# Will this change to a Trainium2 kernel pass its check?

The kernel runs 3 model parts in a row (cnx2, whispe, mpt1b) on the 8 cores of one Trainium2 chip. It is written with Tile and Bass and kept as a source tree under src/, which a build step joins into one file. The check builds it, runs it in the instruction-level simulator with the race detector on, and compares the outputs with a reference. The source before the change passes.

## The change

~~~diff
--- a/src/cnx2/plan.py
+++ b/src/cnx2/plan.py
@@ -3,7 +3,7 @@
 from concourse.expressions_rust import smax, smin
 from src.cnx2.config import C, F, G, HALO, HID, OWN, ROWS, T, TAPS
 from src.common import columns, rows
-from src.common.state import BF, F32, P, spread
+from src.common.state import BF, F32, P, spread, whole
 TAP_VECTORS = ("cnx2_taps0",)
 VECTORS = ("cnx2_g_a0", "cnx2_b_a0", "cnx2_b_up0", "cnx2_grn0")
 def plan(p):
@@ -36,21 +36,24 @@
     p.add("c_yt", [P, C], BF, "attn", "oproj")
 def front_loads(k):
     first = smin(smax(k.pid * OWN - HALO, 0), T - ROWS)
-    k.stream.load(k.t("c_x")[:], k.ins["cnx2_x"][bass.ds(first, ROWS), :])
     shift = np.array([[3.0]] + [[0.0]] * 6 + [[-3.0]], np.float32)
     table = k.nc.inline_tensor(shift, name="cnx2_shift")
-    k.stream.load(k.t("c_shift")[:], spread(table[bass.ds(k.pid, 1), :], [P, 1]))
+    return [
+        whole(k, "c_x", k.ins["cnx2_x"][bass.ds(first, ROWS), :]),
+        whole(k, "c_shift", spread(table[bass.ds(k.pid, 1), :], [P, 1])),
+    ]
 def up_loads(k):
-    k.stream.load(k.t("c_wup")[:], k.ins["cnx2_w_up0"][:, :].rearrange("(g p) f -> p g f", p=P))
+    return [whole(k, "c_wup", k.ins["cnx2_w_up0"][:, :].rearrange("(g p) f -> p g f", p=P))]
 def scale_loads(k):
-    k.stream.load(k.t("c_ls")[:], spread(k.ins["cnx2_ls0"][:].unsqueeze(0), [P, C]))
-    k.stream.load(k.t("c_lrow")[:], k.ins["cnx2_b_down0"][:].unsqueeze(0))
+    return [
+        whole(k, "c_ls", spread(k.ins["cnx2_ls0"][:].unsqueeze(0), [P, C])),
+        whole(k, "c_lrow", k.ins["cnx2_b_down0"][:].unsqueeze(0)),
+    ]
 def down_loads(k):
-    k.stream.load(k.t("c_wdn")[:], k.ins["cnx2_w_down0"][:, :].rearrange("(f p) c -> p f c", p=P))
+    return [whole(k, "c_wdn", k.ins["cnx2_w_down0"][:, :].rearrange("(f p) c -> p f c", p=P))]
 def residual_loads(k):
-    x = k.ins["cnx2_x"]
-    for at, i in enumerate((4, 5, 4, 5, 0, 1, 2, 3)):
-        k.stream.load(k.t("c_xr")[16 * at : 16 * at + 16, :], x[bass.ds(k.pid * 16 + 128 * i, 16), :])
+    x, r = k.ins["cnx2_x"], k.t("c_xr")
+    return [[(r, r[16 * at : 16 * at + 16, :], x[bass.ds(k.pid * 16 + 128 * i, 16), :]) for at, i in enumerate((4, 5, 4, 5, 0, 1, 2, 3))]]
 def views(k, names):
     v = [k.ins[n] for n in names]
     return [x[:].rearrange("(n p) -> n p", p=P) if len(x.shape) == 1 else x[:, :].rearrange("j (g p) -> (j g) p", p=P) for x in v]
--- a/src/cnx2/up.py
+++ b/src/cnx2/up.py
@@ -9,8 +9,7 @@
         tiles = [(2 * wave + a, n, k.bank(4 * wave + 2 * a + n, [P, N], F32, "up")) for a in range(2) for n in range(2)]
         for chunk in range(2):
             if wave == 0 and chunk == 1:
-                k.stream.after(last)
-                window()
+                window(last)
             for f, n, ps in tiles:
                 for i in range(4):
                     g = 4 * chunk + i
--- a/src/common/columns.py
+++ b/src/common/columns.py
@@ -3,11 +3,15 @@
     p.add(f"{name}_rows", [rows, P], BF, "start", "norm0")
     p.add(f"{name}_b", [P, rows], BF, "start", last)
     p.add(f"{name}_f", [P, rows], F32, "start", last)
+def copies(k, name, vectors):
+    rows, at, out = k.t(f"{name}_rows"), 0, []
+    for v in vectors:
+        out.append((rows, rows[at : at + v.shape[0], :], v))
+        at += v.shape[0]
+    return out
 def load(k, name, vectors, engine):
-    rows, at = k.t(f"{name}_rows"), 0
-    for v in vectors:
-        engine.dma_start(rows[at : at + v.shape[0], :], v)
-        at += v.shape[0]
+    for _, out, src in copies(k, name, vectors):
+        engine.dma_start(out, src)
 def turn(k, name, vectors, bank):
     rows = k.t(f"{name}_rows")
     total = sum(v.shape[0] for v in vectors)
--- a/src/common/consts.py
+++ b/src/common/consts.py
@@ -1,6 +1,6 @@
 import numpy as np
 from concourse import bass, mybir
-from src.common.state import BF, F32, P
+from src.common.state import BF, F32, P, whole
 EQ = mybir.AluOpType.is_equal
 def plan(p):
     p.add("ident", [P, P], BF, "start", "end")
@@ -43,12 +43,14 @@
         for j in range(8):
             b[r, 8 * r + j, j] = 1
     return q.reshape(P, 4, 64), h.reshape(P, 2, 8), b
-def load(k):
+def loads(k):
     q, h, b = pick_tables()
     both = np.concatenate([q.reshape(P, 256), h.reshape(P, 16)], axis=1)
-    k.stream.load(k.t("pick_f")[:], k.nc.inline_tensor(both, name="pick_table")[:, :])
     table = k.nc.inline_tensor(b, name="pick_b_table")
-    k.stream.load(k.t("pick_b")[:], table[bass.ds(k.pid, 1), :, :].rearrange("o b j -> (o b) j"))
+    return [
+        whole(k, "pick_f", k.nc.inline_tensor(both, name="pick_table")[:, :]),
+        whole(k, "pick_b", table[bass.ds(k.pid, 1), :, :].rearrange("o b j -> (o b) j")),
+    ]
 def cast(k):
     k.dve.tensor_copy(k.t("pick_q")[:].rearrange("p i n -> p (i n)"), k.t("pick_f")[:, :256])
     k.dve.tensor_copy(k.t("pick_h")[:].rearrange("p h j -> p (h j)"), k.t("pick_f")[:, 256:])
--- a/src/common/filler.py
+++ /dev/null
@@ -1,11 +0,0 @@
-class Filler:
-    def __init__(self):
-        self.steps = []
-    def add(self, *steps):
-        self.steps += steps
-    def take(self, n=1):
-        for _ in range(min(n, len(self.steps))):
-            self.steps.pop(0)()
-    def rest(self):
-        self.take(len(self.steps))
-
--- a/src/common/state.py
+++ b/src/common/state.py
@@ -15,6 +15,9 @@
         return self.arena.get(name)
     def bank(self, first, shape, dtype=F32, name="ps"):
         return self.arena.bank(first, shape, dtype, name)
+def whole(k, name, src):
+    t = k.t(name)
+    return [(t, t[:], src)]
 def spread(ap, shape):
     return ap.broadcast_to(list(shape))
 
--- a/src/common/stream.py
+++ b/src/common/stream.py
@@ -1,14 +1,21 @@
 from concourse import mybir
 SYNC = mybir.DependencyInfo(mybir.DependencyClass.Sync, mybir.DependencyReason.DATA)
+RING = 32
+PER_COPY = 16
 class Stream:
     def __init__(self, k):
-        self.k, self.gate = k, None
-    def after(self, instruction):
-        self.gate = instruction
-    def load(self, tile, src):
-        d = self.k.sp.dma_start(tile, src)
-        if self.gate is not None:
-            self.k.tc.add_manual_dep(d.ins, self.gate.ins.name, SYNC, reason="window of the stream")
-            self.gate = None
-        return d
+        self.k, self.turn = k, 0
+        self.ring = [k.tc.alloc_semaphore(f"stream_{i}") for i in range(RING)]
+    def window(self, name, entries, after=None):
+        done = {}
+        with self.k.tc.tile_critical(name=f"stream_{name}", done=done) as section:
+            if after is not None:
+                self.k.tc.add_manual_dep(section, after.ins.name, SYNC, reason="window of the stream")
+            for copies in entries:
+                sem = self.ring[self.turn % RING]
+                self.turn += 1
+                for _, out, src in copies:
+                    self.k.sp.dma_start(out, src).then_inc(sem, PER_COPY)
+                tiles = list({id(t): t for t, _, _ in copies}.values())
+                done[(sem, PER_COPY * len(copies))] = tiles
 
--- a/src/mpt1b/plan.py
+++ b/src/mpt1b/plan.py
@@ -1,18 +1,18 @@
 from src.common import columns
-from src.common.state import BF, F32, P
+from src.common.state import BF, F32, P, whole
 from src.mpt1b.config import B, CHUNKS, COLS, E, G, HPC, PAIRS, PAST, RUN
 VECTORS = ("mpt1b_g_a",)
 ROWS = 2 * G
 def plan(p):
-    p.add("m_wraw", [P, 2 * G, 3, COLS], BF, "attn", "norm3")
-    p.add("m_w", [P, G, 3, COLS], BF, "oproj", "qkv3")
-    p.add("m_wtmp", [P, 3, COLS], F32, "oproj", "norm3")
-    p.add("m_wo", [P, 2 * G, COLS], BF, "ffn", "oproj3")
+    p.add("m_wraw", [P, 2 * G, 3, COLS], BF, "down", "qkv")
+    p.add("m_w", [P, G, 3, COLS], BF, "turn", "qkv3")
+    p.add("m_wtmp", [P, 3, COLS], F32, "turn", "qkv")
+    p.add("m_wo", [P, 2 * G, COLS], BF, "oproj", "oproj3")
     turned = (("start", "norm0", "norm0"), ("start", "norm0", "norm0"), ("up", "grn", "grn"), ("up", "norm1", "turn"))
     for i, (loaded, begin, end) in enumerate(turned):
         p.add(f"m_k{i}", [P, CHUNKS // 4, RUN, E], BF, loaded, end)
         p.add(f"m_kT{i}", [E, PAIRS // 4, PAST], BF, begin, "scores")
-        p.add(f"m_v{i}", [P, PAIRS // 4, E], BF, "ffn", "mix")
+        p.add(f"m_v{i}", [P, PAIRS // 4, E], BF, "attn", "mix")
     p.add("m_slope", [PAIRS, 1], BF, "start", "norm0")
     p.add("m_nslope", [PAIRS, 1], F32, "start", "norm0")
     p.add("m_alibi", [PAIRS, PAST + 1], F32, "start", "scores")
@@ -32,17 +32,15 @@
     p.add("m_own", [B, COLS], BF, "oproj3", "end")
 def key_loads(k, quarters):
     past = k.ins["mpt1b_k_past"][:, :, :, :].flatten().rearrange("(q c p j e) -> q p c j e", q=4, p=P, j=RUN, e=E)
-    for i in quarters:
-        k.stream.load(k.t(f"m_k{i}")[:], past[i])
+    return [whole(k, f"m_k{i}", past[i]) for i in quarters]
 def weight_loads(k):
-    w = k.ins
-    for i, n in enumerate("qkv"):
-        k.stream.load(k.t("m_wraw")[:, :, i, :], w[f"mpt1b_w_{n}"][:, :].rearrange("(g p) f -> p g f", p=P))
-def value_loads(k):
-    for i in range(4):
-        k.stream.load(k.t(f"m_v{i}")[:], k.ins["mpt1b_v_past"][i * B // 4 : (i + 1) * B // 4, :, :, :].rearrange("b h s e -> s (b h) e"))
+    w = k.t("m_wraw")
+    return [[(w, w[:, :, i, :], k.ins[f"mpt1b_w_{n}"][:, :].rearrange("(g p) f -> p g f", p=P)) for i, n in enumerate("qkv")]]
+def value_loads(k, quarters):
+    past = k.ins["mpt1b_v_past"]
+    return [whole(k, f"m_v{i}", past[i * B // 4 : (i + 1) * B // 4, :, :, :].rearrange("b h s e -> s (b h) e")) for i in quarters]
 def project_loads(k):
-    k.stream.load(k.t("m_wo")[:], k.ins["mpt1b_w_o"][:, :].rearrange("(g p) f -> p g f", p=P))
+    return [whole(k, "m_wo", k.ins["mpt1b_w_o"][:, :].rearrange("(g p) f -> p g f", p=P))]
 def views(k):
     return [k.ins[v][:].rearrange("(n p) -> n p", p=P) for v in VECTORS]
 
--- a/src/schedule.py
+++ b/src/schedule.py
@@ -3,7 +3,6 @@
 from src.cnx2 import plan as cplan
 from src.common import columns, consts, deliver, exchange, gains, rows
 from src.common.arena import Arena, Plan
-from src.common.filler import Filler
 from src.common.state import Ctx
 from src.mpt1b import kcache, mix, scores
 from src.mpt1b import oproj as moproj
@@ -50,18 +49,14 @@
     taps_v, cv, wv = cplan.views(k, cplan.TAP_VECTORS), cplan.views(k, cplan.VECTORS), wplan.views(k) + mplan.views(k)
     columns.load(k, "ct", taps_v, k.act)
     k.pid = k.sp.partition_id()
-    cplan.front_loads(k)
+    k.stream.window("front", cplan.front_loads(k) + cplan.up_loads(k) + mplan.key_loads(k, (0, 1)))
     consts.make(k)
     conv.offsets(k)
     consts.warm(k, 8, 6)
     columns.load(k, "cv", cv, k.act)
     kcache.slopes(k, k.act)
-    cplan.up_loads(k)
-    columns.load(k, "wm", wv, k.sp)
-    mplan.key_loads(k, (0, 1))
-    consts.load(k)
-    cplan.residual_loads(k)
-    cplan.scale_loads(k)
+    small = consts.loads(k) + cplan.residual_loads(k) + cplan.scale_loads(k) + [columns.copies(k, "wm", wv)]
+    k.stream.window("small", small)
     (taps,), (taps_b,) = columns.turn(k, "ct", taps_v, 7)
     diagonals = conv.diagonals(k, taps, taps_b)
     next(diagonals)
@@ -86,10 +81,9 @@
 def first_layer(k, x, c_grn, keys):
     alternate(keys[:16])
     consts.warm(k, 4, 6)
-    def window():
-        cplan.down_loads(k)
-        mplan.key_loads(k, (2, 3))
-        wplan.attention_loads(k)
+    def window(after):
+        loads = cplan.down_loads(k) + mplan.key_loads(k, (2, 3)) + wplan.attention_loads(k)
+        k.stream.window("up", loads, after)
     up.up(k, pieces(k.t("rx_a"), 2, 96), window, lambda: finish.bias_rows(k))
     consts.table(k, EXP)
     y0 = finish.begin(k, slice(64, 128), (6, 7))
@@ -104,8 +98,7 @@
         for i in range(4):
             first = down.down(k, part, half, i, i, i)
             if half == i == 0:
-                k.stream.after(first)
-                wplan.project_loads(k)
+                k.stream.window("down", mplan.weight_loads(k), first)
         x.scatter_rows(recv[:, half, :, :].rearrange("p i c -> p (i c)"), part[:, half, :, :].rearrange("p i c -> p (i c)"))
     return y0
 def second_layer(k, x, y0, vectors, keys):
@@ -128,14 +121,24 @@
     gather_groups(k, x, h1T, k.t("w_h1"))
     for half, ps in enumerate(y0):
         k.act.copy(k.t("c_y0")[OWN, 512 * half : 512 * half + 512], ps)
-    alternate(keys[25:])
+    joins = mqkv.joins(k, m_g)
+    for i, step in enumerate(keys[25:]):
+        step("act")
+        if i < 4:
+            joins.pop(0)()
+    x.scatter_rows(recvt.rearrange("p h i c -> p (h i c)"), partt[:].rearrange("p h i c -> p (h i c)"))
     x.gather_rows(k.t("rx_y0")[:], k.t("c_y0")[64:80, :])
-    x.scatter_rows(recvt.rearrange("p h i c -> p (h i c)"), partt[:].rearrange("p h i c -> p (h i c)"))
     consts.warm(k, 8, 5)
-    qkv.qkv(k, h1T)
-    wplan.forward_loads(k)
-    mplan.weight_loads(k)
+    last = qkv.project(k, h1T)
+    joins.pop(0)()
+    joins.pop(0)()
+    k.stream.window("attn", wplan.project_loads(k) + wplan.forward_loads(k) + mplan.value_loads(k, (0, 1)), last)
+    qkv.finish(k)
     qkv.turn_v(k, 5)
+    yt = finish.begin(k, slice(0, 32), (2, 3))
+    for half in range(2):
+        finish.sums(k, yt, half, recvt[:, half, :, :])
+        k.act.copy(k.t("c_yt")[64:96, 512 * half : 512 * half + 512], yt[half])
     attn.attend(k)
     x.scatter(k.t("rx_mix")[:], k.t("w_mix")[:].rearrange("p s a t -> p s (a t)"))
     k.pool.tensor_copy(k.t("c_y0")[LOW, :], k.t("rx_y0")[LOW, :])
@@ -144,25 +147,19 @@
     x2 = oproj.begin(k, (0, 1))
     for step in gains.scale(k, k.t("w_wup"), g_m):
         step()
-    yt = finish.begin(k, slice(0, 32), (2, 3))
-    for half in range(2):
-        finish.sums(k, yt, half, recvt[:, half, :, :])
-        k.act.copy(k.t("c_yt")[64:96, 512 * half : 512 * half + 512], yt[half])
-    oproj.project(k, x2, k.t("rx_mix"))
-    fill = Filler()
-    fill.add(*mqkv.joins(k, m_g))
-    fill.take(2)
+    for step in joins:
+        step()
+    deliver.rows(k, x, "tx_0", k.t("c_y0"), 4, k.outs[0][:512, :])
+    deliver.rows(k, x, "tx_1", k.t("c_yt"), 2, k.outs[0][512:, :])
+    last = oproj.project(k, x2, k.t("rx_mix"))
+    k.stream.window("oproj", mplan.value_loads(k, (2, 3)) + mplan.project_loads(k), last)
     n = rows.normalize(k, "w_n2", x2, slice(0, 128), 1e-5)
     rows.turn(k, n, slice(0, 128), (4, 5), [(k.t("w_h2c"), LOW), (k.t("w_h2o"), OWN)])
-    gather_groups(k, x, pieces(k.t("rx_b"), 2, 64), k.t("w_h2o"))
     ffn.up_crit(k, (2, 3))
     oproj.keep(k, x2)
-    fill.take(1)
     ffn.down_crit(k, 6)
     x.scatter_tokens(k.t("rx_crit")[:], k.t("w_partc")[:])
-    deliver.rows(k, x, "tx_0", k.t("c_y0"), 4, k.outs[0][:512, :])
-    deliver.rows(k, x, "tx_1", k.t("c_yt"), 2, k.outs[0][512:, :])
-    fill.take(1)
+    gather_groups(k, x, pieces(k.t("rx_b"), 2, 64), k.t("w_h2o"))
     y1c = wfinish.begin(k, (0, 1), 0, 8, k.t("pick_b")[:])
     wfinish.crit_sums(k, y1c, k.t("rx_crit")[:])
     n = rows.normalize(k, "w_n3", y1c, slice(0, 8), 1e-5)
@@ -172,16 +169,11 @@
     k.dve.tensor_copy(k.t("w_y1c")[:, 512:1024], y1c[1])
     rows.turn(k, k.t("w_y1c")[:], slice(0, 8), (6, 7), [(n3T[:, 1, :, :], slice(0, 8))])
     x.gather(k.t("rx_n3")[:].rearrange("p r a t -> p r (a t)"), n3T[:].rearrange("p a g j -> p (a g j)"))
-    fill.rest()
 def last_part(k, x):
     h2T, part = pieces(k.t("rx_b"), 2, 64), k.t("w_part")
     recv = k.t("rx_c")[:].rearrange("p (h i c) -> p h i c", h=2, i=4)
     for f in range(4):
-        last = ffn.up(k, f, h2T, 2 + f % 2)
-        if f == 0:
-            k.stream.after(last)
-            mplan.value_loads(k)
-            mplan.project_loads(k)
+        ffn.up(k, f, h2T, 2 + f % 2)
     consts.table(k, EXP)
     n3 = k.t("rx_n3")
     mqkv.qkv(k, n3, 6)
--- a/src/whispe/attn.py
+++ b/src/whispe/attn.py
@@ -14,37 +14,37 @@
     m = k.t("w_m")
     k.dve.tensor_reduce(m[:, 0, i : i + 1], ps[:], AX, MAX, negate=True)
     k.act.activation(k.t("w_p")[:, t, h, :], ps[:], EXP, bias=m[:, 0, i : i + 1], accum_out=m[:, 1, i : i + 1])
-def divide(k, i):
-    t, h = STEPS[i]
-    p, m = k.t("w_p")[:, t, h, :], k.t("w_m")
-    k.dve.reciprocal(m[:, 2, i : i + 1], m[:, 1, i : i + 1])
-    k.dve.tensor_scalar(p, p, m[:, 2, i : i + 1], None, MUL)
 def turn(k, i):
     t, h = STEPS[i]
     ps = k.bank(5 + i % 2, [P, R, P], BF, "turn")
     for r in range(R):
         k.pe.transpose(ps[:, r, :], k.t("w_p")[:, t, h, r * P : (r + 1) * P], k.t("ident")[:])
     (k.dve.tensor_copy if i % 4 == 3 else k.act.copy)(k.t("w_pT")[:, t, h, :, :], ps[:])
-def mix(k, t):
-    v, pT, out = k.t("w_v"), k.t("w_pT"), k.t("w_mix")
-    ps = k.bank(7, [P, P], F32, "mix")
-    for h in range(HPC):
-        at = slice(h * E, h * E + E)
-        for r in range(R):
-            k.pe.matmul(ps[at, :], v[:, r, at], pT[:, t, h, r, :], start=r == 0, stop=r == R - 1)
-    k.dve.tensor_copy(out[:, :, 1, 16 * t : 16 * t + 16], ps[:].rearrange("p (s q) -> p s q", q=16))
+def mix(k, i, ps):
+    t, h = STEPS[i]
+    at, m = slice(h * E, h * E + E), k.t("w_m")
+    for r in range(R):
+        k.pe.matmul(ps[:, at], k.t("w_pT")[:, t, h, r, :], k.t("w_v")[:, r, at], start=r == 0, stop=r == R - 1)
+    k.dve.reciprocal(m[:, 2, i : i + 1], m[:, 1, i : i + 1])
+    k.dve.tensor_scalar(k.t("w_rows")[:, t, at], ps[:, at], m[:, 2, i : i + 1], None, MUL)
+def place(k, t):
+    out = k.t("w_mix")
+    ps = k.bank(3, [P, P], BF, "mixT")
+    k.pe.transpose(ps[:], k.t("w_rows")[:, t, :], k.t("ident")[:])
+    k.act.copy(out[:, :, 1, 16 * t : 16 * t + 16], ps[:].rearrange("p (s q) -> p s q", q=16))
     if t == 0:
-        k.dve.tensor_copy(k.t("w_mixc")[:], ps[:, 0:64])
-        k.pool.tensor_copy(out[:, :, 0, :], spread(k.t("w_mixc")[:].unsqueeze(1), [P, 8, 64]))
+        k.act.copy(out[:, :, 0, :], spread(ps[:, 0:64].unsqueeze(1), [P, 8, 64]))
 def attend(k):
     n = len(STEPS)
-    for i in range(n + 2):
+    for i in range(n + 5):
         if i < n:
             exponent(k, i, scores(k, i))
-        if 1 <= i <= n:
-            divide(k, i - 1)
-        if i >= 2:
+        if 2 <= i < n + 2:
             turn(k, i - 2)
-            if i % 2:
-                mix(k, (i - 2) // 2)
+        if 3 <= i < n + 3:
+            if (i - 3) % HPC == 0:
+                rows = k.bank((7, 2)[(i - 3) // HPC % 2], [P, P], F32, "mix")
+            mix(k, i - 3, rows)
+        if i >= 5 and (i - 5) % HPC == HPC - 1:
+            place(k, (i - 5) // HPC)
 
--- a/src/whispe/oproj.py
+++ b/src/whispe/oproj.py
@@ -12,7 +12,8 @@
     w = k.t("w_wo")
     for h, ps in enumerate(halves):
         for r in range(8):
-            k.pe.matmul(ps, mix[:, r, :], w[:, r, 512 * h : 512 * h + 512], start=False, stop=r == 7)
+            last = k.pe.matmul(ps, mix[:, r, :], w[:, r, 512 * h : 512 * h + 512], start=False, stop=r == 7)
+    return last
 def keep(k, halves):
     for h, ps in enumerate(halves):
         k.act.copy(k.t("w_x2")[:, 512 * h : 512 * h + 512], ps)
--- a/src/whispe/plan.py
+++ b/src/whispe/plan.py
@@ -1,17 +1,17 @@
 from src.common import columns, rows
-from src.common.state import BF, F32, P
+from src.common.state import BF, F32, P, whole
 from src.whispe.config import C, F, G, HID, HPC, OWN, R, T
 VECTORS = ("whispe_g_a", "whispe_b_a", "whispe_g_m", "whispe_b_m", "whispe_b_q", "whispe_b_k", "whispe_b_v", "whispe_b_up")
 ROWS = 4 * G + 3 + F
 def plan(p):
     p.add("w_wqkv", [P, G, 3, P], BF, "up", "qkv")
-    p.add("w_wo", [P, 8, C], BF, "down", "oproj")
+    p.add("w_wo", [P, 8, C], BF, "qkv", "oproj")
     p.add("w_wup", [P, G, HID], BF, "qkv", "ffn")
     p.add("w_wdn", [P, F, C], BF, "qkv", "mix")
     p.add("w_bqkv", [P, 3], F32, "start", "qkv")
     p.add("w_bup", [P, F], F32, "start", "ffn")
-    p.add("w_bo", [1, C], BF, "down", "oproj")
-    p.add("w_bd", [1, C], BF, "down", "end")
+    p.add("w_bo", [1, C], BF, "qkv", "oproj")
+    p.add("w_bd", [1, C], BF, "qkv", "end")
     rows.plan(p, "w_n1", "norm1", "norm1")
     p.add("w_h1", [P, G, OWN], BF, "norm1", "qkv")
     for n in "qkv":
@@ -20,8 +20,8 @@
     p.add("w_m", [P, 3, HPC * R], F32, "attn", "attn")
     p.add("w_p", [P, R, HPC, T], BF, "attn", "attn")
     p.add("w_pT", [P, R, HPC, R, P], BF, "attn", "attn")
+    p.add("w_rows", [P, R, P], BF, "attn", "attn")
     p.add("w_mix", [P, 8, 2, OWN], BF, "attn", "oproj")
-    p.add("w_mixc", [P, OWN], BF, "attn", "attn")
     p.add("w_x2", [P, C], F32, "oproj", "end")
     rows.plan(p, "w_n2", "norm2", "norm2")
     p.add("w_h2c", [P, G, OWN], BF, "norm2", "crit")
@@ -35,17 +35,19 @@
     p.add("w_part", [P, 2, 4, 512], BF, "scores", "end")
     p.add("w_y1", [P, C], BF, "end", "end")
 def attention_loads(k):
-    w = k.ins
-    for i, n in enumerate("qkv"):
-        k.stream.load(k.t("w_wqkv")[:, :, i, :], w[f"whispe_w_{n}"][:, :].rearrange("(g p) f -> p g f", p=P))
+    w = k.t("w_wqkv")
+    return [[(w, w[:, :, i, :], k.ins[f"whispe_w_{n}"][:, :].rearrange("(g p) f -> p g f", p=P)) for i, n in enumerate("qkv")]]
 def project_loads(k):
-    k.stream.load(k.t("w_wo")[:], k.ins["whispe_w_o"][:, :].rearrange("(r p) c -> p r c", p=P))
-    for t, n in (("w_bo", "whispe_b_o"), ("w_bd", "whispe_b_down")):
-        k.stream.load(k.t(t)[:], k.ins[n][:].unsqueeze(0))
+    return [
+        whole(k, "w_wo", k.ins["whispe_w_o"][:, :].rearrange("(r p) c -> p r c", p=P)),
+        whole(k, "w_bo", k.ins["whispe_b_o"][:].unsqueeze(0)),
+        whole(k, "w_bd", k.ins["whispe_b_down"][:].unsqueeze(0)),
+    ]
 def forward_loads(k):
-    w = k.ins
-    k.stream.load(k.t("w_wup")[:], w["whispe_w_up"][:, :].rearrange("(g p) f -> p g f", p=P))
-    k.stream.load(k.t("w_wdn")[:], w["whispe_w_down"][:, :].rearrange("(f p) c -> p f c", p=P))
+    return [
+        whole(k, "w_wup", k.ins["whispe_w_up"][:, :].rearrange("(g p) f -> p g f", p=P)),
+        whole(k, "w_wdn", k.ins["whispe_w_down"][:, :].rearrange("(f p) c -> p f c", p=P)),
+    ]
 def views(k):
     return [k.ins[v][:].rearrange("(n p) -> n p", p=P) for v in VECTORS]
 
--- a/src/whispe/qkv.py
+++ b/src/whispe/qkv.py
@@ -7,8 +7,8 @@
         for g in range(G):
             k.pe.matmul(ps[:, i : i + 1], w[:, g, i, :], narrow[:, g : g + 1], start=g == 0, stop=g == G - 1)
     k.dve.tensor_tensor(k.t("w_bqkv")[:], ps[:], own, ADD)
-def qkv(k, h1T):
-    ps = {n: k.bank(bank, [P, T], F32, n) for _, n, bank, _ in ORDER}
+def project(k, h1T):
+    ps = k.held = {n: k.bank(bank, [P, T], F32, n) for _, n, bank, _ in ORDER}
     for chunk in range(2):
         for at, n, _, _ in ORDER:
             for i in range(4):
@@ -16,9 +16,11 @@
                 rhs = h1T[:, chunk, :, i, :].rearrange("p r (i q) -> p i r q", q=16)
                 last = k.pe.matmul(ps[n][:], k.t("w_wqkv")[:, g, at, :], rhs, start=g == 0, stop=g == G - 1)
             if chunk == 1 and n == "k":
-                k.stream.after(last)
+                mark = last
+    return mark
+def finish(k):
     for at, n, _, scale in ORDER:
-        k.dve.tensor_scalar(k.t(f"w_{n}T")[:], ps[n][:], k.t("w_bqkv")[:, at : at + 1], scale, ADD, MUL)
+        k.dve.tensor_scalar(k.t(f"w_{n}T")[:], k.held[n][:], k.t("w_bqkv")[:, at : at + 1], scale, ADD, MUL)
 def turn_v(k, bank):
     ps = k.bank(bank, [P, R, P], BF, "v")
     for r in range(R):
~~~

## Review

The change replaces single stream loads by windows inside a tile_critical section with a ring of 32 semaphores, and moves many lifetimes. What order of phases does src/schedule.py set before the change?

~~~text
$ cat -n src/schedule.py | sed -n '1,80p'
1	from concourse import mybir
2	from src.cnx2 import conv, down, finish, grn, up
3	from src.cnx2 import plan as cplan
4	from src.common import columns, consts, deliver, exchange, gains, rows
5	from src.common.arena import Arena, Plan
6	from src.common.filler import Filler
7	from src.common.state import Ctx
8	from src.mpt1b import kcache, mix, scores
9	from src.mpt1b import oproj as moproj
10	from src.mpt1b import plan as mplan
11	from src.mpt1b import qkv as mqkv
12	from src.whispe import attn, ffn, oproj, qkv
13	from src.whispe import finish as wfinish
14	from src.whispe import plan as wplan
15	STAGES = (
16	    "start conv norm0 up grn down tail norm1 turn qkv attn oproj norm2 crit norm3 ffn qkv3 scores softmax mix oproj3 end"
17	).split()
18	OWN, LOW = slice(64, 128), slice(0, 64)
19	EXP, GELU = mybir.ActivationFunctionType.Exp, mybir.ActivationFunctionType.Gelu_apprx_tanh
20	def plan_all():
21	    p = Plan(STAGES)
22	    consts.plan(p)
23	    exchange.plan(p)
24	    deliver.plan(p)
25	    cplan.plan(p)
26	    wplan.plan(p)
27	    mplan.plan(p)
28	    columns.plan(p, "wm", wplan.ROWS + mplan.ROWS, "crit")
29	    return p
30	def run(tc, ins, outs):
31	    plan = plan_all()
32	    print("SBUF bytes a partition:", plan.place())
33	    with tc.sbuf_pool(name="arena", bufs=1) as sbuf, tc.psum_pool(name="banks", bufs=1) as psum:
34	        k = Ctx(tc, ins, outs, Arena(plan, sbuf, psum))
35	        with exchange.Exchange(k) as x, tc.manual_schedule():
36	            c_grn, vectors = front(k, x)
37	            keys = kcache.turns(k, (4, 5))
38	            y0 = first_layer(k, x, c_grn, keys)
39	            second_layer(k, x, y0, vectors, keys)
40	            last_part(k, x)
41	def pieces(t, c, n):
42	    return t[:, : c * 32 * n].rearrange("p (c r g t) -> p c r g t", c=c, r=8, g=4)
43	def gather_groups(k, x, out, own):
44	    for c in range(2):
45	        x.gather(out[:, c, :, :, :].rearrange("p r g t -> p r (g t)"), own[:, 4 * c : 4 * c + 4, :].rearrange("p g t -> p (g t)"))
46	def alternate(steps):
47	    for i, step in enumerate(steps):
48	        step("dve" if i % 2 else "act")
49	def front(k, x):
50	    taps_v, cv, wv = cplan.views(k, cplan.TAP_VECTORS), cplan.views(k, cplan.VECTORS), wplan.views(k) + mplan.views(k)
51	    columns.load(k, "ct", taps_v, k.act)
52	    k.pid = k.sp.partition_id()
53	    cplan.front_loads(k)
54	    consts.make(k)
55	    conv.offsets(k)
56	    consts.warm(k, 8, 6)
57	    columns.load(k, "cv", cv, k.act)
58	    kcache.slopes(k, k.act)
59	    cplan.up_loads(k)
60	    columns.load(k, "wm", wv, k.sp)
61	    mplan.key_loads(k, (0, 1))
62	    consts.load(k)
63	    cplan.residual_loads(k)
64	    cplan.scale_loads(k)
65	    (taps,), (taps_b,) = columns.turn(k, "ct", taps_v, 7)
66	    diagonals = conv.diagonals(k, taps, taps_b)
67	    next(diagonals)
68	    conv.selection(k)
69	    conv.turn(k)
70	    next(diagonals, None)
71	    consts.make_rest(k)
72	    halves = conv.convolve(k)
73	    n = rows.normalize(k, "c_n", halves, slice(0, 96), 1e-6)
74	    rows.turn(k, n, slice(0, 96), (4, 5), [(k.t("c_h"), slice(0, 96))])
75	    gather_groups(k, x, pieces(k.t("rx_a"), 2, 96), k.t("c_h"))
76	    (c_ga, _, c_bup, c_grn), (_, c_ba, _, _) = columns.turn(k, "cv", cv, 7)
77	    gains.bias(k, k.t("c_bup")[:], k.t("c_wup"), c_ba, c_bup, 6)
78	    for step in gains.scale(k, k.t("c_wup"), c_ga):
79	        step()
80	    vectors = columns.turn(k, "wm", wv, 7)
~~~

Lines 15 to 17 give the stage order, and line 35 opens a manual schedule; windows sit inside it. How does src/common/arena.py place tiles and banks?

~~~text
$ cat -n src/common/arena.py | sed -n '1,80p'
1	from concourse import mybir
2	SBUF_BYTES = 207 * 1024
3	BANK = 2048
4	SIZE = {mybir.dt.bfloat16: 2, mybir.dt.float32: 4}
5	class Spec:
6	    def __init__(self, name, shape, dtype, first, last):
7	        self.name, self.shape, self.dtype, self.first, self.last = name, list(shape), dtype, first, last
8	        n = SIZE[dtype]
9	        for d in shape[1:]:
10	            n *= d
11	        self.bytes = -(-n // 32) * 32
12	        self.offset = None
13	    def meets(self, other):
14	        return self.first <= other.last and other.first <= self.last
15	class Plan:
16	    def __init__(self, stages):
17	        self.order = {s: i for i, s in enumerate(stages)}
18	        self.specs = {}
19	    def add(self, name, shape, dtype, first, last):
20	        assert name not in self.specs, name
21	        self.specs[name] = Spec(name, shape, dtype, self.order[first], self.order[last])
22	    def _first_fit(self, order):
23	        done = []
24	        for s in order:
25	            at = 0
26	            for o in sorted((o for o in done if o.meets(s)), key=lambda o: o.offset):
27	                if at + s.bytes <= o.offset:
28	                    break
29	                at = max(at, o.offset + o.bytes)
30	            s.offset = at
31	            done.append(s)
32	        return max(s.offset + s.bytes for s in done)
33	    def place(self):
34	        specs = list(self.specs.values())
35	        keys = (
36	            lambda s: (-(s.last - s.first) * s.bytes, s.name),
37	            lambda s: (-s.bytes, s.first - s.last, s.name),
38	            lambda s: (s.first - s.last, -s.bytes, s.name),
39	            lambda s: (-(s.bytes // 4096), s.first - s.last, s.name),
40	            lambda s: (s.first, -s.last, -s.bytes, s.name),
41	            lambda s: (-s.last, s.first, -s.bytes, s.name),
42	        )
43	        best = min(range(len(keys)), key=lambda i: self._first_fit(sorted(specs, key=keys[i])))
44	        top = self._first_fit(sorted(specs, key=keys[best]))
45	        assert top <= SBUF_BYTES, f"the plan needs {top} bytes of each partition"
46	        return top
47	class Arena:
48	    def __init__(self, plan, sbuf, psum):
49	        self.plan, self.sbuf, self.psum, self.made = plan, sbuf, psum, {}
50	    def get(self, name):
51	        if name not in self.made:
52	            s = self.plan.specs[name]
53	            self.made[name] = self.sbuf.tile(s.shape, s.dtype, name=name, offset=s.offset)
54	        return self.made[name]
55	    def bank(self, first, shape, dtype=mybir.dt.float32, name="ps"):
56	        return self.psum.tile(list(shape), dtype, name=f"{name}_b{first}", offset=first * BANK)
~~~

Arena.get in src/common/arena.py line 50 makes a tile at its first use and Plan.place picks offsets from lifetimes, while bank hands out PSUM by index. Where do docs/ speak of critical sections?

~~~text
$ grep -rnE 'critical|alloc_semaphore|manual_schedule' docs
(library or docs, not printed)
~~~

The doc search pointed to docs/trainium-docs/programming-models/02-tile.md, with critical sections around lines 118 to 176. Which lifetimes does src/cnx2/plan.py give to c_yt, c_y0, c_wdn, c_xr and the rest?

~~~text
$ cat -n src/cnx2/plan.py | sed -n '1,60p'
1	import numpy as np
2	from concourse import bass
3	from concourse.expressions_rust import smax, smin
4	from src.cnx2.config import C, F, G, HALO, HID, OWN, ROWS, T, TAPS
5	from src.common import columns, rows
6	from src.common.state import BF, F32, P, spread
7	TAP_VECTORS = ("cnx2_taps0",)
8	VECTORS = ("cnx2_g_a0", "cnx2_b_a0", "cnx2_b_up0", "cnx2_grn0")
9	def plan(p):
10	    columns.plan(p, "ct", TAPS * G, "conv")
11	    columns.plan(p, "cv", 2 * G + 2 * F, "grn")
12	    p.add("c_x", [ROWS, C], BF, "start", "conv")
13	    p.add("c_shift", [P, 1], F32, "start", "conv")
14	    p.add("c_iota", [P, ROWS], F32, "start", "conv")
15	    p.add("c_sel", [P, ROWS], BF, "start", "conv")
16	    p.add("c_xT", [P, G, ROWS], BF, "conv", "conv")
17	    p.add("c_diag", [P, G, TAPS, P], BF, "start", "conv")
18	    rows.plan(p, "c_n", "conv", "norm0")
19	    p.add("c_h", [P, G, OWN], BF, "norm0", "up")
20	    p.add("c_wup", [P, G, HID], BF, "start", "up")
21	    p.add("c_bup", [P, F], F32, "start", "up")
22	    p.add("c_wdn", [P, F, C], BF, "start", "tail")
23	    p.add("c_ls", [P, C], BF, "start", "grn")
24	    p.add("c_lrow", [1, C], BF, "start", "grn")
25	    p.add("c_brow", [1, C], F32, "up", "grn")
26	    p.add("c_bhi", [1, C], BF, "up", "attn")
27	    p.add("c_blo", [1, C], BF, "up", "attn")
28	    p.add("c_xr", [P, C], BF, "start", "attn")
29	    p.add("c_hid", [P, F, T], BF, "up", "tail")
30	    p.add("c_junk", [P, 384], BF, "up", "up")
31	    p.add("c_ss", [P, 2, F], F32, "up", "grn")
32	    p.add("c_g", [P, 24], F32, "grn", "grn")
33	    p.add("c_part", [P, 2, 4, 512], BF, "down", "norm1")
34	    p.add("c_partt", [P, 2, 2, 512], BF, "tail", "attn")
35	    p.add("c_y0", [P, C], BF, "norm1", "oproj")
36	    p.add("c_yt", [P, C], BF, "attn", "oproj")
37	def front_loads(k):
38	    first = smin(smax(k.pid * OWN - HALO, 0), T - ROWS)
39	    k.stream.load(k.t("c_x")[:], k.ins["cnx2_x"][bass.ds(first, ROWS), :])
40	    shift = np.array([[3.0]] + [[0.0]] * 6 + [[-3.0]], np.float32)
41	    table = k.nc.inline_tensor(shift, name="cnx2_shift")
42	    k.stream.load(k.t("c_shift")[:], spread(table[bass.ds(k.pid, 1), :], [P, 1]))
43	def up_loads(k):
44	    k.stream.load(k.t("c_wup")[:], k.ins["cnx2_w_up0"][:, :].rearrange("(g p) f -> p g f", p=P))
45	def scale_loads(k):
46	    k.stream.load(k.t("c_ls")[:], spread(k.ins["cnx2_ls0"][:].unsqueeze(0), [P, C]))
47	    k.stream.load(k.t("c_lrow")[:], k.ins["cnx2_b_down0"][:].unsqueeze(0))
48	def down_loads(k):
49	    k.stream.load(k.t("c_wdn")[:], k.ins["cnx2_w_down0"][:, :].rearrange("(f p) c -> p f c", p=P))
50	def residual_loads(k):
51	    x = k.ins["cnx2_x"]
52	    for at, i in enumerate((4, 5, 4, 5, 0, 1, 2, 3)):
53	        k.stream.load(k.t("c_xr")[16 * at : 16 * at + 16, :], x[bass.ds(k.pid * 16 + 128 * i, 16), :])
54	def views(k, names):
55	    v = [k.ins[n] for n in names]
56	    return [x[:].rearrange("(n p) -> n p", p=P) if len(x.shape) == 1 else x[:, :].rearrange("j (g p) -> (j g) p", p=P) for x in v]
~~~

Which tiles does src/common/exchange.py use for the receives that the change reorders?

~~~text
$ cat -n src/common/exchange.py | sed -n '1,80p'
1	from src.common import deliver
2	from src.common.state import BF, F32, P
3	GROUPS = [list(range(8))]
4	COUNT = 24
5	def plan(p):
6	    p.add("rx_a", [P, 6144], BF, "start", "end")
7	    p.add("rx_b", [P, 4096], BF, "start", "end")
8	    p.add("rx_c", [P, 4096], BF, "start", "end")
9	    p.add("rx_grn", [P, 8], F32, "start", "end")
10	    p.add("rx_y0", [P, 1024], BF, "start", "end")
11	    p.add("rx_mix", [P, 8, P], BF, "start", "end")
12	    p.add("rx_crit", [P, 512], BF, "start", "end")
13	    p.add("rx_n3", [P, 8, 2, 64], BF, "start", "end")
14	    p.add("rx_mix3", [P, 8, P], BF, "start", "end")
15	    p.add("rx_y2", [64, 8, 256], BF, "start", "end")
16	BUFFERS = ("rx_a", "rx_b", "rx_c", "rx_grn", "rx_y0", "rx_mix", "rx_crit", "rx_n3", "rx_mix3", "rx_y2")
17	class Exchange:
18	    def __init__(self, k):
19	        self.k, self.used = k, 0
20	        self.block = k.tc.collective(replica_groups=GROUPS, shared_outs=[k.t(b)[:] for b in BUFFERS + deliver.BUFFERS], sems=COUNT)
21	    def __enter__(self):
22	        self.cc = self.block.__enter__()
23	        return self
24	    def __exit__(self, *e):
25	        return self.block.__exit__(*e)
26	    def slot(self):
27	        self.used += 1
28	        return self.cc.sems[self.used - 1]
29	    def _send(self, out, in_, **pattern):
30	        sem = self.slot()
31	        inc = self.cc.remote_dma_broadcast_einops(out, in_, remote_sem=sem, **pattern)
32	        self.cc.wait_inc(sem, inc, acquire=[out])
33	    def gather(self, out, in_):
34	        self._send(out, in_, repeat="R p f -> S p R f")
35	    def scatter(self, out, in_):
36	        self._send(out, in_, rearrange="R p S f -> S p R f")
37	    def scatter_rows(self, out, in_):
38	        self._send(out, in_, rearrange="R (S q) f -> S (R q) f")
39	    def gather_rows(self, out, in_):
40	        self._send(out, in_, repeat="R q f -> S (R q) f")
41	    def scatter_tokens(self, out, in_):
42	        self._send(out, in_, rearrange="R (h S j) f -> S (R h j) f", sizes=dict(h=2, j=8))
~~~

Entries count 5, 6, 4, 1, 7 and 3 over the six windows, 26 in all, below RING 32, so the ring does not wrap. Which tiles end at qkv?

~~~text
$ cat -n src/whispe/plan.py | sed -n '1,50p'
1	from src.common import columns, rows
2	from src.common.state import BF, F32, P
3	from src.whispe.config import C, F, G, HID, HPC, OWN, R, T
4	VECTORS = ("whispe_g_a", "whispe_b_a", "whispe_g_m", "whispe_b_m", "whispe_b_q", "whispe_b_k", "whispe_b_v", "whispe_b_up")
5	ROWS = 4 * G + 3 + F
6	def plan(p):
7	    p.add("w_wqkv", [P, G, 3, P], BF, "up", "qkv")
8	    p.add("w_wo", [P, 8, C], BF, "down", "oproj")
9	    p.add("w_wup", [P, G, HID], BF, "qkv", "ffn")
10	    p.add("w_wdn", [P, F, C], BF, "qkv", "mix")
11	    p.add("w_bqkv", [P, 3], F32, "start", "qkv")
12	    p.add("w_bup", [P, F], F32, "start", "ffn")
13	    p.add("w_bo", [1, C], BF, "down", "oproj")
14	    p.add("w_bd", [1, C], BF, "down", "end")
15	    rows.plan(p, "w_n1", "norm1", "norm1")
16	    p.add("w_h1", [P, G, OWN], BF, "norm1", "qkv")
17	    for n in "qkv":
18	        p.add(f"w_{n}T", [P, T], BF, "qkv", "attn")
19	    p.add("w_v", [P, R, P], BF, "qkv", "attn")
20	    p.add("w_m", [P, 3, HPC * R], F32, "attn", "attn")
21	    p.add("w_p", [P, R, HPC, T], BF, "attn", "attn")
22	    p.add("w_pT", [P, R, HPC, R, P], BF, "attn", "attn")
23	    p.add("w_mix", [P, 8, 2, OWN], BF, "attn", "oproj")
24	    p.add("w_mixc", [P, OWN], BF, "attn", "attn")
25	    p.add("w_x2", [P, C], F32, "oproj", "end")
26	    rows.plan(p, "w_n2", "norm2", "norm2")
27	    p.add("w_h2c", [P, G, OWN], BF, "norm2", "crit")
28	    p.add("w_h2o", [P, G, OWN], BF, "norm2", "ffn")
29	    p.add("w_hidc", [P, F, OWN], BF, "crit", "crit")
30	    p.add("w_partc", [P, 512], BF, "crit", "norm3")
31	    p.add("w_y1c", [8, C], BF, "norm3", "end")
32	    rows.plan(p, "w_n3", "norm3", "norm3")
33	    p.add("w_n3T", [P, 2, G, 8], BF, "norm3", "qkv3")
34	    p.add("w_hid", [P, F, T], BF, "ffn", "mix")
35	    p.add("w_part", [P, 2, 4, 512], BF, "scores", "end")
36	    p.add("w_y1", [P, C], BF, "end", "end")
37	def attention_loads(k):
38	    w = k.ins
39	    for i, n in enumerate("qkv"):
40	        k.stream.load(k.t("w_wqkv")[:, :, i, :], w[f"whispe_w_{n}"][:, :].rearrange("(g p) f -> p g f", p=P))
41	def project_loads(k):
42	    k.stream.load(k.t("w_wo")[:], k.ins["whispe_w_o"][:, :].rearrange("(r p) c -> p r c", p=P))
43	    for t, n in (("w_bo", "whispe_b_o"), ("w_bd", "whispe_b_down")):
44	        k.stream.load(k.t(t)[:], k.ins[n][:].unsqueeze(0))
45	def forward_loads(k):
46	    w = k.ins
47	    k.stream.load(k.t("w_wup")[:], w["whispe_w_up"][:, :].rearrange("(g p) f -> p g f", p=P))
48	    k.stream.load(k.t("w_wdn")[:], w["whispe_w_down"][:, :].rearrange("(f p) c -> p f c", p=P))
49	def views(k):
50	    return [k.ins[v][:].rearrange("(n p) -> n p", p=P) for v in VECTORS]
~~~

How many steps does joins yield and which of m_wraw, m_wtmp and m_w does each use, against the new last stage qkv?

~~~text
$ cat -n src/mpt1b/qkv.py | sed -n '1,60p'
1	from concourse import bass
2	from src.common.state import ADD, BF, F32, MUL, P
3	from src.mpt1b.config import B, E, G, HPC, SCALE
4	def joins(k, gain):
5	    raw, w, tmp = k.t("m_wraw"), k.t("m_w"), k.t("m_wtmp")
6	    def step(g):
7	        k.dve.tensor_scalar(tmp[:], raw[:, g, :, :], gain[:, g : g + 1], None, MUL)
8	        k.dve.scalar_tensor_tensor(w[:, g, :, :], raw[:, G + g, :, :], gain[:, G + g : G + g + 1], tmp[:], MUL, ADD)
9	    return [lambda *engine, g=g: step(g) for g in range(G)]
10	def qkv(k, n3, bank):
11	    ps = k.bank(bank, [E, 3 * HPC, B], F32, "qkv")
12	    for i in range(3):
13	        for hd in range(HPC):
14	            for g in range(G):
15	                k.pe.matmul(ps[:, i * HPC + hd, :], k.t("m_w")[:, g, i, hd * E : hd * E + E], n3[:, :, 0, 8 * g : 8 * g + 8], start=g == 0, stop=g == G - 1)
16	    q, kk, v = (ps[:, i * HPC : i * HPC + HPC, :] for i in range(3))
17	    k.act.mul(k.t("m_qT")[:], q, SCALE)
18	    k.dve.tensor_scalar(k.t("m_qs")[:], q, SCALE, None, MUL)
19	    k.dve.tensor_tensor(k.t("m_qk")[:].rearrange("p b h -> p h b"), k.t("m_qs")[:], kk, MUL)
20	    k.act.copy(k.t("m_vT")[:].rearrange("p b h -> p h b"), v)
21	def residual(k, n3):
22	    own = n3[:, :, 1, bass.ds(k.pid_dve % 4 * 16, 16)].rearrange("p r (g j) -> p r g j", j=8)
23	    k.dve.tensor_copy(k.t("m_y1")[:].rearrange("p g (r j) -> p r g j", j=8), own)
~~~

Which tile plans and constants does the whole of src/ hold, so that placement can be worked through?

~~~text
$ grep -rnE 'p\.add\(|^[A-Z, ]+ = ' src
src/mpt1b/config.py:1:B, C, HEADS, E, PAST = 64, 2048, 16, 128, 128
src/mpt1b/config.py:2:G = C // 256
src/mpt1b/config.py:3:HPC = HEADS // 8
src/mpt1b/config.py:4:PAIRS = B * HPC
src/mpt1b/config.py:5:COLS = C // 8
src/mpt1b/config.py:6:EPS = 1e-5
src/mpt1b/config.py:7:SCALE = 0.088388348
src/mpt1b/config.py:8:RUN = 4
src/mpt1b/config.py:9:CHUNKS = PAIRS // RUN
src/mpt1b/config.py:10:SHARDS = {
src/mpt1b/plan.py:4:VECTORS = ("mpt1b_g_a",)
src/mpt1b/plan.py:5:ROWS = 2 * G
src/mpt1b/plan.py:7:    p.add("m_wraw", [P, 2 * G, 3, COLS], BF, "attn", "norm3")
src/mpt1b/plan.py:8:    p.add("m_w", [P, G, 3, COLS], BF, "oproj", "qkv3")
src/mpt1b/plan.py:9:    p.add("m_wtmp", [P, 3, COLS], F32, "oproj", "norm3")
src/mpt1b/plan.py:10:    p.add("m_wo", [P, 2 * G, COLS], BF, "ffn", "oproj3")
src/mpt1b/plan.py:13:        p.add(f"m_k{i}", [P, CHUNKS // 4, RUN, E], BF, loaded, end)
src/mpt1b/plan.py:14:        p.add(f"m_kT{i}", [E, PAIRS // 4, PAST], BF, begin, "scores")
src/mpt1b/plan.py:15:        p.add(f"m_v{i}", [P, PAIRS // 4, E], BF, "ffn", "mix")
src/mpt1b/plan.py:16:    p.add("m_slope", [PAIRS, 1], BF, "start", "norm0")
src/mpt1b/plan.py:17:    p.add("m_nslope", [PAIRS, 1], F32, "start", "norm0")
src/mpt1b/plan.py:18:    p.add("m_alibi", [PAIRS, PAST + 1], F32, "start", "scores")
src/mpt1b/plan.py:19:    p.add("m_y1", [P, 2, B], BF, "qkv3", "oproj3")
src/mpt1b/plan.py:20:    p.add("m_qs", [E, HPC, B], F32, "qkv3", "scores")
src/mpt1b/plan.py:21:    p.add("m_qT", [E, HPC, B], BF, "qkv3", "scores")
src/mpt1b/plan.py:22:    p.add("m_qk", [E, B, HPC], F32, "qkv3", "scores")
src/mpt1b/plan.py:23:    p.add("m_vT", [E, B, HPC], F32, "qkv3", "mix")
src/mpt1b/plan.py:24:    p.add("m_sT", [P, PAIRS], F32, "scores", "scores")
src/mpt1b/plan.py:25:    p.add("m_s", [PAIRS, PAST + 1], F32, "scores", "softmax")
src/mpt1b/plan.py:26:    p.add("m_st", [PAIRS, 4], F32, "scores", "mix")
src/mpt1b/plan.py:27:    p.add("m_p", [PAIRS, PAST], BF, "scores", "mix")
src/mpt1b/plan.py:28:    p.add("m_pT", [PAST, PAIRS], BF, "scores", "mix")
src/mpt1b/plan.py:29:    p.add("m_dg", [PAIRS, PAIRS], F32, "scores", "mix")
src/mpt1b/plan.py:30:    p.add("m_new", [E, PAIRS], F32, "mix", "mix")
src/mpt1b/plan.py:31:    p.add("m_mix", [E, HPC, B], BF, "mix", "oproj3")
src/mpt1b/plan.py:32:    p.add("m_own", [B, COLS], BF, "oproj3", "end")
src/mpt1b/scores.py:4:EXP = mybir.ActivationFunctionType.Exp
src/main.py:6:AXES = ("core_a", "core_b", "hbm")
src/cnx2/grn.py:4:COPY = mybir.ActivationFunctionType.Copy
src/cnx2/config.py:1:T, C, H, TAPS = 768, 1024, 4096, 7
(171 lines in all)
~~~

What does 02-tile.md say of pool.tile with offset, when older tiles on the same bytes are still used later?

~~~text
$ grep -rnE 'offset=|released|release_inst' docs/trainium-docs/programming-models/02-tile.md
(library or docs, not printed)
~~~

G is 8 (C 2048 // 256), so joins has 8 steps: 4 in the keys loop, 2 after qkv.project, 2 after oproj.begin, which read m_wraw and m_wtmp past their new last stage qkv. The doc search pointed to 02-tile.md lines 48 to 61. What happens there with a late user?

~~~text
$ cat -n docs/trainium-docs/programming-models/02-tile.md | sed -n '46,68p'
(library or docs, not printed)
~~~

02-tile.md says a tile's first write waits until tiles written earlier on its bytes had their last use, so a tile of attend on m_wraw's bytes would wait for joins queued behind it on DVE. Which tiles do the files of src/common plan, with which shapes and spans?

~~~text
$ grep -rnE 'p\.add\(|BUFFERS|^def |^[A-Z]+ = ' src/common
src/common/arena.py:3:BANK = 2048
src/common/arena.py:4:SIZE = {mybir.dt.bfloat16: 2, mybir.dt.float32: 4}
src/common/gains.py:2:def bias(k, out, w, shift, own, bank):
src/common/gains.py:9:def scale(k, w, gain):
src/common/stream.py:2:SYNC = mybir.DependencyInfo(mybir.DependencyClass.Sync, mybir.DependencyReason.DATA)
src/common/rows.py:3:IDENTITY = mybir.ActivationFunctionType.Identity
src/common/rows.py:4:def plan(p, name, first, last):
src/common/rows.py:5:    p.add(f"{name}_st", [P, 16], F32, first, last)
src/common/rows.py:6:    p.add(f"{name}_n", [P, 1024], BF, first, last)
src/common/rows.py:7:def normalize(k, name, halves, at, eps, fill=None):
src/common/rows.py:21:def turn(k, rows, at, banks, outs):
src/common/state.py:3:BF = mybir.dt.bfloat16
src/common/state.py:6:AX = mybir.AxisListType.X
src/common/state.py:7:CORES = 8
src/common/state.py:8:P = 128
src/common/state.py:18:def spread(ap, shape):
src/common/consts.py:4:EQ = mybir.AluOpType.is_equal
src/common/consts.py:5:def plan(p):
src/common/consts.py:6:    p.add("ident", [P, P], BF, "start", "end")
src/common/consts.py:7:    p.add("ident_f", [P, P], F32, "start", "end")
src/common/consts.py:8:    p.add("ones_f", [P, P], F32, "start", "end")
src/common/consts.py:9:    p.add("ones_b", [1, P], BF, "start", "end")
src/common/consts.py:10:    p.add("idle", [P, 512], BF, "start", "end")
src/common/consts.py:11:    p.add("half", [P, 4], F32, "start", "grn")
src/common/consts.py:12:    p.add("minus_half", [P, 1], F32, "start", "end")
src/common/consts.py:13:    p.add("pick_f", [P, 272], F32, "start", "norm0")
src/common/consts.py:14:    p.add("pick_q", [P, 4, 64], BF, "start", "end")
src/common/consts.py:15:    p.add("spare", [P, 1], F32, "start", "end")
src/common/consts.py:16:    p.add("pick_h", [P, 2, 8], BF, "start", "end")
src/common/consts.py:17:    p.add("pick_b", [P, 8], F32, "start", "end")
src/common/consts.py:18:def make(k):
src/common/consts.py:25:def make_rest(k):
src/common/consts.py:30:def warm(k, n, bank):
src/common/consts.py:34:def pick_tables():
src/common/consts.py:46:def load(k):
src/common/consts.py:52:def cast(k):
src/common/consts.py:55:def table(k, func):
src/common/columns.py:2:def plan(p, name, rows, last):
src/common/columns.py:3:    p.add(f"{name}_rows", [rows, P], BF, "start", "norm0")
src/common/columns.py:4:    p.add(f"{name}_b", [P, rows], BF, "start", last)
(67 lines in all)
~~~

Which constants does the whispe config give for R, T, HID, F, G, HPC and OWN?

~~~text
$ grep -rnE = src/whispe/config.py
1:T, C, H, HEADS, E = 512, 1024, 4096, 16, 64
2:G = C // 128
3:OWN = T // 8
4:HPC = HEADS // 8
5:HID = H // 8
6:F = HID // 128
7:R = T // 128
8:EPS = 1e-5
9:SCALE = 0.125
10:SHARDS = {
~~~

Which buffers does src/common/deliver.py plan, to sum the bytes live at attn?

~~~text
$ cat -n src/common/deliver.py | sed -n '1,40p'
1	from concourse import bass, mybir
2	from concourse.libnrt import get_dma_mask_from_physical, logical_to_physical_core_id
3	from src.common.state import BF, P
4	POOL, SP = mybir.EngineType.Pool, mybir.EngineType.SP
5	NODE_CORES = 128
6	def plan(p):
7	    p.add("tx_0", [P, 4, 1024], BF, "start", "end")
8	    p.add("tx_1", [P, 2, 1024], BF, "start", "end")
9	BUFFERS = ("tx_0", "tx_1")
10	def route(arm):
11	    first = logical_to_physical_core_id(arm.logical - arm.logical % 8)
12	    return first % 8, arm.pa.rid, get_dma_mask_from_physical(logical_to_physical_core_id(arm.logical), first)
13	def engines(arm, s):
14	    base = arm.logical - arm.logical % 8
15	    return bin(get_dma_mask_from_physical(logical_to_physical_core_id(base + s), logical_to_physical_core_id(base))).count("1")
16	def rows(k, x, name, y, n, out):
17	    buf, cc, sem = k.t(name), x.cc, x.slot()
18	    for i in range(n):
19	        k.sp.dma_start(out[128 * i : 128 * i + 16, :], y[64 + 16 * i : 80 + 16 * i, :])
20	    for arm in k.tc.SwitchCoreId([POOL, SP], n=NODE_CORES):
21	        r = arm.logical % 8
22	        if r:
23	            pid, rid, mask = route(arm)
24	            to = lambda i: bass.Dst(buf[16 * r : 16 * r + 16, i, :], rid=rid, pnc=pid, write_sem=sem.sem)
25	            pieces = [([bass.Src(y[64 + 16 * i : 80 + 16 * i, :])], [to(i)]) for i in range(n)]
26	            cc.remote_dma_fused([bass.RemoteDMATransfer(pieces=pieces, dma_engine_mask=mask)])
27	        else:
28	            cc.wait_inc(sem, sum(engines(arm, s) for s in range(1, 8)), acquire=[buf[:]])
29	            k.sp.dma_start(out.rearrange("(i p) c -> p i c", p=P)[16:, :, :], buf[16:, :, :])
~~~

deliver.py lines 7 and 8 give tx_0 8192 and tx_1 4096 bytes. With the printed specs, key index 1 of arena.py line 37 places m_wtmp at 137216 to 140288 and w_p at 139264 to 147456. Other ring and DMA orders were followed only in part. Does the check stop on that overlap?

## Verdict

1. The change ends m_wraw and m_wtmp at qkv (norm3 before) and splits the 8 joins (mpt1b/config.py line 2, mpt1b/qkv.py line 9): 4 in the keys loop, 2 after qkv.project, 2 after oproj.begin, behind attn.attend. Those last 2 still use both tiles on DVE.
2. Before, m_wraw was planned from attn to norm3 and m_wtmp from oproj to norm3, so by Spec.meets no tile live at attn could lie on m_wraw, and none live from oproj to norm3 on either.
3. Placement: the planned live tiles at attn need 211104 bytes of 211968. Sorting by bytes (arena.py line 37) reaches that bound. There w_wdn ends at 131072, w_wqkv takes 131072 to 137216, m_wtmp (8..9, 3072 bytes) goes to 137216 to 140288, since m_v3, m_wo and w_p do not meet it. w_p, put where m_wo will lie, has 139264 to 147456. They share 1024 bytes. By the same order m_v0 to m_v2 cover m_wraw.
4. 02-tile.md line 48: a first write waits for the last use of tiles written earlier on its bytes. exponent's ACT write of w_p thus waits for the last join, which the manual schedule keeps behind attend on DVE, and attend's DVE work needs w_p. That is a cycle.
5. Semaphores: 26 entries on a ring of 32, each counting 16 per copy, so no count is shared; closed. PSUM banks of finish.begin against attend, and receive order, remain open, weighed lower.
6. The overlap weighs most: deadlock.

Forecast: deadlock.

## The check

~~~text
tile_stack_cnx2_whispe_mpt1b.py: 33 modules, 1112 lines
E   concourse.bass_interp.DeadlockException: Deadlock detected!
E   Tile m_v0_967 (needed by I-2348, InstRemoteWaitInc from src/common/stream.py:11) is waiting for a slot of tag 'offset=0 bytes=8192 bufs=1 align_bytes=32' of pool 'arena' (bufs=1); live tiles on the bytes of that tag's free slots: m_wraw_708.
E   Tile w_p_1017 (needed by I-1018, InstActivation from src/whispe/attn.py:16) is waiting for a slot of tag 'offset=139264 bytes=8192 bufs=1 align_bytes=32' of pool 'arena' (bufs=1); live tiles on the bytes of that tag's free slots: m_wtmp_867.
E   If tiles on the same bytes must be live at the same time, give one of them other bytes, for example with offset= or a larger ring window.
Core 0 deadlocked waiting for tile slot m_v0_967 (space=SB, bytes=1048576, tag=Some("offset=0 bytes=8192 bufs=1 align_bytes=32_arena_95")) in I-2348
Core 0 deadlocked waiting for tile slot w_p_1017 (space=SB, bytes=1048576, tag=Some("offset=139264 bytes=8192 bufs=1 align_bytes=32_arena_95")) in I-1018
(cores stuck: [0]; every core's waits and its program are in check.log)
1 failed
~~~

## Finding the cause

The check stopped the build on m_wraw under m_v0 and m_wtmp under w_p, offset 139264, as traced. Two joins come after attend. How many steps does kcache.turns return, and so how many does the loop over keys[25:] run?

~~~text
$ grep -rnE 'def |for |return|append|range|yield|copy' src/mpt1b/kcache.py
4:def turns(k, banks):
5:    def step(n, engine="act"):
9:        for j in range(RUN):
11:        out = kT[:, RUN * c : RUN * c + RUN, :].rearrange("p n (j i) -> p j n i", j=RUN)
12:        (k.act.copy if engine == "act" else k.dve.tensor_copy)(out, ps[:].rearrange("p j (n i) -> p j n i", n=RUN))
13:    return [lambda *engine, n=n: step(n, *engine) for n in range(CHUNKS)]
14:def slopes(k, engine):
15:    for h in range(HPC):
17:def alibi(k):
20:    k.pool.iota(a[:, :PAST].rearrange("p (j i) -> p j i", j=RUN), pattern=[[-1, RUN], [-RUN, PAST // RUN]], base=PAST, channel_multiplier=0, allow_small_or_imprecise_dtypes=True)
~~~

kcache.turns returns one step for each n in range(CHUNKS) (line 13). Do any other lines of src/ touch joins, m_wraw or m_wtmp after the attn window?

~~~text
$ grep -rnE 'joins|m_wraw|m_wtmp|keys\[' src
src/mpt1b/plan.py:7:    p.add("m_wraw", [P, 2 * G, 3, COLS], BF, "down", "qkv")
src/mpt1b/plan.py:9:    p.add("m_wtmp", [P, 3, COLS], F32, "turn", "qkv")
src/mpt1b/plan.py:37:    w = k.t("m_wraw")
src/mpt1b/qkv.py:4:def joins(k, gain):
src/mpt1b/qkv.py:5:    raw, w, tmp = k.t("m_wraw"), k.t("m_w"), k.t("m_wtmp")
src/schedule.py:82:    alternate(keys[:16])
src/schedule.py:91:        for step in keys[16:24]:
src/schedule.py:118:    n = rows.normalize(k, "w_n1", y0, OWN, 1e-5, lambda: keys[24]("act"))
src/schedule.py:124:    joins = mqkv.joins(k, m_g)
src/schedule.py:125:    for i, step in enumerate(keys[25:]):
src/schedule.py:128:            joins.pop(0)()
src/schedule.py:133:    joins.pop(0)()
src/schedule.py:134:    joins.pop(0)()
src/schedule.py:150:    for step in joins:
src/common/arena.py:43:        best = min(range(len(keys)), key=lambda i: self._first_fit(sorted(specs, key=keys[i])))
src/common/arena.py:44:        top = self._first_fit(sorted(specs, key=keys[best]))
~~~

CHUNKS is 32 (PAIRS 128 // RUN 4), so keys[25:] has 7 steps, and the grep shows the joins at lines 128, 133, 134 and 150 of src/schedule.py. The grep lists no join after line 150. Can 6 joins in the loop and 2 after qkv.project end both tiles before the attn window, without another wait in the scheduler?

Tile's scheduler stops the build: m_v0 waits for the bytes of m_wraw, w_p for those of m_wtmp (offset 139264). The change ends both tiles at qkv (src/mpt1b/plan.py lines 7 and 9), so the arena may place attn tiles on them. G is 8, so joins has 8 steps, but src/schedule.py runs 4 in the loop over keys[25:] (the test i < 4) and 2 at lines 133 and 134. The last 2 run at line 150, behind attn.attend on DVE in the manual schedule. The first write of w_p in exponent needs them done, while attend's DVE work ahead of them needs w_p. The loop's count of 4 together with the shortened lifetimes set it off.

~~~diff
--- a/src/schedule.py
+++ b/src/schedule.py
@@ -124,7 +124,7 @@
     joins = mqkv.joins(k, m_g)
     for i, step in enumerate(keys[25:]):
         step("act")
-        if i < 4:
+        if i < 6:
             joins.pop(0)()
     x.scatter_rows(recvt.rearrange("p h i c -> p (h i c)"), partt[:].rearrange("p h i c -> p (h i c)"))
     x.gather_rows(k.t("rx_y0")[:], k.t("c_y0")[64:80, :])
@@ -146,8 +146,6 @@
     gains.bias(k, k.t("w_bup")[:], k.t("w_wup"), b_m, b_up, 7)
     x2 = oproj.begin(k, (0, 1))
     for step in gains.scale(k, k.t("w_wup"), g_m):
-        step()
-    for step in joins:
         step()
     deliver.rows(k, x, "tx_0", k.t("c_y0"), 4, k.outs[0][:512, :])
     deliver.rows(k, x, "tx_1", k.t("c_yt"), 2, k.outs[0][512:, :])
~~~

All 8 joins come before the attn window, so m_wraw and m_wtmp have no user left when m_v0 and w_p are written. The build likely gets past both tile slots and the check likely passes. The order of the PSUM banks around attend remains the less certain part.

~~~text
tile_stack_cnx2_whispe_mpt1b.py: 33 modules, 1110 lines
Relative error of output 0 in the simulator: 2.845e-03
Relative error of output 1 in the simulator: 4.492e-03
Relative error of output 2 in the simulator: 5.539e-03
1 passed
~~~

The fix was run again with one part left out at a time (lines of the changed kernel):
- src/schedule.py:127: needed; without it: E   concourse.bass_interp.WorkerFailure: Worker process crashed during simulation: 2 (exit code 1), 5 (exit code 1), 6 (exit code 1), 7 (exit code 1), 8 (exit code 1)
- src/schedule.py:149: not needed, the check passes without it.

What is left of the fix, which passes:

~~~diff
--- a/src/schedule.py
+++ b/src/schedule.py
@@ -124,7 +124,7 @@
     joins = mqkv.joins(k, m_g)
     for i, step in enumerate(keys[25:]):
         step("act")
-        if i < 4:
+        if i < 6:
             joins.pop(0)()
     x.scatter_rows(recvt.rearrange("p h i c -> p (h i c)"), partt[:].rearrange("p h i c -> p (h i c)"))
     x.gather_rows(k.t("rx_y0")[:], k.t("c_y0")[64:80, :])
~~~

## Why

The change ends m_wraw and m_wtmp at qkv in src/mpt1b/plan.py, and the arena gives part of their bytes to m_v0 and w_p. Two of the 8 joins in src/schedule.py still use both tiles after attn.attend. By docs/trainium-docs/programming-models/02-tile.md, a tile placed with offset= is first written only after earlier-written tiles on its bytes were used for the last time. So w_p waits for DVE joins written behind attend, whose DVE work needs w_p. The build stopped on both slots; with i < 6 alone, all joins precede the attn window and the check passes. The runs do not isolate either overlap. Here the build failed with joins using the tiles past their planned last stage, and it held with every join inside the planned stages.

Read before the verdict: src/schedule.py:1-80, src/common/arena.py:1-80, src/cnx2/plan.py:1-60, src/common/exchange.py:1-80, src/whispe/plan.py:1-50, src/mpt1b/qkv.py:1-60, docs/trainium-docs/programming-models/02-tile.md:46-68, src/common/deliver.py:1-40.
